# Will this change to a Trainium2 kernel pass its check?

The kernel runs 3 model parts in a row (vith, minicpm2, bitnet) on the 8 cores of one Trainium2 chip. It is written with Tile and Bass and kept as a source tree under src/, which a build step joins into one file. The check builds it, runs it in the instruction-level simulator with the race detector on, and compares the outputs with a reference. The source before the change passes.

## The change

~~~diff
--- a/src/bitnet/chain.py
+++ b/src/bitnet/chain.py
@@ -25,6 +25,7 @@
     yield need("x2")
     yield need("b_wo")
     x1 = yield from oproj.project(env, rings, every, mix.tile, t["b_wo"], s.x2, cols["g_m"])
+    env.done("b_x1")
     yield wait(5.5)
     hid = open_("b_hid", [Landing("b_hidall", [HM, 8, KH * 96])])
     yield need("b_wup")
--- a/src/common/mm.py
+++ b/src/common/mm.py
@@ -2,7 +2,7 @@
 def accumulate(env, ps, pairs, columns, every=4, rank=2):
     first, n = True, 0
     for lhsT, rhs, last in pairs:
-        env.nc.tensor.matmul(ps, lhsT=lhsT, rhs=rhs, start=first, stop=last)
+        env.last_matmul = env.nc.tensor.matmul(ps, lhsT=lhsT, rhs=rhs, start=first, stop=last)
         first, n = False, n + 1
         if n == every and not last:
             yield pe(columns, n, bulk=rank)
--- a/src/common/stream.py
+++ b/src/common/stream.py
@@ -1,5 +1,7 @@
+from concourse import mybir
 from src.common.env import BF16
 RING = 12
+SYNC = mybir.DependencyInfo(mybir.DependencyClass.Sync, mybir.DependencyReason.DATA)
 RATE = 0.2e6
 LATENCY = 2.0
 BYTES = 2
@@ -16,9 +18,8 @@
         self.loads = {}
     def add(self, name, shape, pieces, item=None, slots=1):
         self.loads[name] = (item or name, shape, pieces, slots)
-    def load(self, *names, queue=None):
+    def load(self, *names, paced=False):
         env = self.env
-        engine = queue or env.nc.sync
         tiles = []
         for name in names:
             item, shape, pieces, slots = self.loads.pop(name)
@@ -26,9 +27,14 @@
             sem = self.sems[self.turn % RING]
             self.turn += 1
             moves = pieces(tile)
-            with env.tc.tile_critical(name=f"load_{name}", done={(sem, 16 * len(moves)): [tile[:]]}):
+            if paced:
                 for dst, src in moves:
-                    engine.dma_start(out=dst, in_=src).then_inc(sem, 16)
+                    load = env.nc.sync.dma_start(out=dst, in_=src)
+                    env.tc.add_manual_dep(load.ins, env.last_matmul.ins.name, SYNC, reason="paced load")
+            else:
+                with env.tc.tile_critical(name=f"load_{name}", done={(sem, 16 * len(moves)): [tile[:]]}):
+                    for dst, src in moves:
+                        env.nc.sync.dma_start(out=dst, in_=src).then_inc(sem, 16)
             tiles.append(tile)
             size = BYTES
             for n in shape:
--- a/src/common/weave.py
+++ b/src/common/weave.py
@@ -1,5 +1,5 @@
 from dataclasses import dataclass
-COLUMN = 0.6e-3
+COLUMN = 0.55e-3
 FLOOR = 0.08
 IDLE = 1.5
 @dataclass
--- a/src/minicpm2/chain.py
+++ b/src/minicpm2/chain.py
@@ -3,7 +3,7 @@
 from src.common.weave import need, wait
 from src.minicpm2 import attn, entry, ffn, oproj, qkv
 from src.minicpm2.config import D, KD, KH
-LAG = {"input": {"A": 8.0, "B": 11.0}, "gather": {"0": 6.0, "1": 12.0}, "sum": {"0": 7.0, "1": 12.0}}
+LAG = {"input": {"A": 6.0, "B": 8.0}, "gather": {"0": 5.0, "1": 8.0}, "sum": {"0": 5.0, "1": 9.0}}
 def inputs(env, s, source, rings):
     y0, own = s.y0[source.name], 16 * source.n
     port = env.ports.open(f"m_in{source.name}", [Landing(f"m_hT{source.name}", [128, 8, KD * own])])
@@ -27,7 +27,7 @@
     x1 = yield from oproj.sum_and_norm(env, g, rings, ah, got.tiles, s.mx[int(g.name)], s.cols["m"]["g_m"])
     env.done(f"m_o{g.name}")
     yield wait(LAG["gather"][g.name])
-    yield need("m_wup")
+    env.done(f"hidden_{g.name}")
     hid = yield from ffn.hidden(env, g, rings["mm"], ah.tile, t["m_wgate"], t["m_wup"])
     got = env.ports.open(f"m_part{g.name}", [Landing(f"m_got{g.name}{c}", [128, D]) for c in range(g.n)])
     wd = t["m_wdown"]
--- a/src/schedule.py
+++ b/src/schedule.py
@@ -14,7 +14,7 @@
 from src.common.rope import swap_matrix, table, table_load
 from src.common.stream import Stream
 from src.common.vectors import Vectors
-from src.common.weave import need, weave
+from src.common.weave import need, wait, weave
 from src.minicpm2 import chain as m_chain
 from src.minicpm2 import entry as m_entry
 from src.minicpm2 import loads as m_loads
@@ -44,9 +44,9 @@
         pid = tc.nc.gpsimd.partition_id()
         with tc.manual_schedule():
             program(Env(tc, tc.nc, ins, outs, Arena(BANKS, rehearsal, sbuf, psum, sends), pid))
-def loads(env, s, names):
+def loads(env, s, names, paced=False):
     for name in names:
-        s.tiles[name] = env.stream.load(name)
+        s.tiles[name] = env.stream.load(name, paced=paced)
 def program(env):
     s = SimpleNamespace(tiles={}, y0={}, y1={})
     env.stream = Stream(env)
@@ -64,33 +64,38 @@
     s.cols.update(m=m_loads.vectors(env, s.vecs[1]), b=b_loads.vectors(env, s.vecs[1]))
     s.vecs[1].load()
     table_inputs(env, s)
-    loads(env, s, ["v_rows", "v_wo", "v_wup", "v_wdown"])
+    loads(env, s, ["v_rows", "v_wo", "v_wup", "v_wdown", "m_wqkv", "m_wo", "m_wgate", "m_wup", "m_wdown"])
     s.tables = tables
     env.ports = Ports(env, SECTIONS, env.arena.rehearsal)
     weave(env, [("loads", bulk(env, s)), ("a", express(env, s)), ("b", back(env, s)), ("out", outputs(env, s)), ("cache", cache(env, s))])
 def table_inputs(env, s):
-    s.nat = {n: table_load(env, env.ins[f"minicpm2_{n}"], 512, 32) for n in ("cos", "sin")}
+    s.tab = {n: table_load(env, env.ins[f"minicpm2_{n}"], 512, 32) for n in ("cos", "sin")}
     s.cs = b_rope.load(env)
 def tables(env, s):
     s.vecs[1].turn()
-    s.rope = (table(env, "x.t", "m_cos", s.nat["cos"], 512, 32), table(env, "x.t", "m_sin", s.nat["sin"], 512, 32), swap_matrix(env, "swap32", 32))
+    s.rope = (table(env, "x.t", "m_cos", s.tab["cos"], 512, 32), table(env, "x.t", "m_sin", s.tab["sin"], 512, 32), swap_matrix(env, "swap32", 32))
     s.rot = b_rope.rotation(env, s.cs)
     s.mx = m_entry.homes(env)
     s.mqkv = m_qkv.homes(env)
 def bulk(env, s):
-    yield need("v_qkv")
-    loads(env, s, ["m_wqkv", "m_wo"])
-    yield need("v_attnA")
-    loads(env, s, ["m_wgate", "m_wup", "m_wdown"])
-    yield need("v_oA")
-    loads(env, s, ["b_v", "b_wqkv"])
-    yield need("v_downB")
-    loads(env, s, ["b_wo", "b_wgate"])
-    yield need("qkvB")
-    loads(env, s, ["b_wup"])
+    yield need("up_A")
+    yield wait(2.0)
+    loads(env, s, ["b_v"], paced=True)
+    s.nat = [env.stream.load(f"b_kn{i}", paced=True) for i in range(4)]
+    env.done("b_kn")
+    yield need("up_B")
+    yield wait(2.0)
+    loads(env, s, ["b_wqkv"], paced=True)
+    yield need("qkvA")
+    loads(env, s, ["b_wo"], paced=True)
+    yield need("hidden_0")
+    yield wait(1.0)
+    loads(env, s, ["b_wgate"], paced=True)
     yield need("m_part0")
     s.qblk = b_attn.home(env)
     env.done("b_qblk")
+    yield need("qkvB")
+    loads(env, s, ["b_wup"], paced=True)
     yield need("b_attn")
     loads(env, s, ["b_wd"])
 def express(env, s):
@@ -107,7 +112,7 @@
     yield from m_chain.rest(env, s, G1, Y)
 def outputs(env, s):
     for event, name, y, g, out, half, again in (
-        ("b_in", "y10", s.y1, G0, env.outs[1], 768, 1024), ("b_new", "y0A", s.y0, A, env.outs[0], V_HALF, 0),
+        ("b_in", "y10", s.y1, G0, env.outs[1], 768, 1024), ("b_x1", "y0A", s.y0, A, env.outs[0], V_HALF, 0),
         ("y0B", "y0B", s.y0, B, env.outs[0], V_HALF, 0), ("y11", "y11", s.y1, G1, env.outs[1], 768, 0)):
         yield need(event)
         rows = yield from gather_rows(env, f"rows_{name}", y[g.name], g, half, again)
@@ -116,13 +121,12 @@
             env.done("x2")
         store_rows(env, rows, out, g, half)
 def cache(env, s):
-    yield need("v_oB")
+    yield need("b_kn")
     s.kT = b_cache.home(env)
-    nat = [env.stream.load(f"b_kn{i}") for i in range(4)]
     for i in range(12):
         yield need(f"b_kn{i}")
-        yield b_cache.turn(env, "z", s.kT, nat[i], i)
+        yield b_cache.turn(env, "z", s.kT, s.nat[i], i)
         if i < 8:
-            nat.append(env.stream.load(f"b_kn{i + 4}"))
+            s.nat.append(env.stream.load(f"b_kn{i + 4}", paced=True))
     env.done("b_kT")
 
--- a/src/vith/chain.py
+++ b/src/vith/chain.py
@@ -4,7 +4,7 @@
 from src.common.weave import Pause, need, wait
 from src.vith import attn, ffn, ln_in, oproj, qkv
 from src.vith.config import D, GROUPS, KD, KH, MY_HEADS, SCALE
-LAG = {"gather": {"A": 8.0, "B": 10.0}, "sum": {"A": 9.0, "B": 11.0}}
+LAG = {"gather": {"A": 6.0, "B": 8.0}, "sum": {"A": 6.5, "B": 9.0}}
 def prologue(env, s):
     t, cols = s.tiles, s.cols["v"]
     out, hTs, hs = qkv.homes(env), [env.arena.tile("v_hT", [128, KD, g.width], slots=2) for g in GROUPS], []
@@ -43,6 +43,7 @@
     base2 = yield from oproj.sum_and_norm(env, g, rings, ah, got.tiles, s.base, t["v_rows"][:, 1, :], cols)
     env.done(f"v_o{g.name}")
     yield wait(LAG["gather"][g.name])
+    env.done(f"up_{g.name}")
     hid = yield from ffn.up(env, g, rings["mm"], ah.tile, t["v_wup"], cols["bup"])
     got = env.ports.open(f"v_part{g.name}", [Landing(f"v_got{g.name}{c}", [128, D]) for c in range(g.n)])
     wd = t["v_wdown"]
~~~

## Review

The change adds a paced path in src/common/stream.py that drops tile_critical and the ring semaphore and adds a manual dependency on a matmul. What do the lines of Stream, its semaphores and its event bookkeeping look like before the change?

~~~text
$ cat -n src/common/stream.py | sed -n '1,60p'
1	from src.common.env import BF16
2	RING = 12
3	RATE = 0.2e6
4	LATENCY = 2.0
5	BYTES = 2
6	def columns(tile, src, parts):
7	    n = src.shape[-1] // parts
8	    last = (slice(None),) * (len(src.shape) - 1)
9	    return [(tile[(*last, slice(i * n, (i + 1) * n))], src[(*last, slice(i * n, (i + 1) * n))]) for i in range(parts)]
10	class Stream:
11	    def __init__(self, env):
12	        self.env = env
13	        self.sems = [env.tc.alloc_semaphore(f"stream{i}") for i in range(RING)]
14	        self.turn = 0
15	        self.free = 0.0
16	        self.loads = {}
17	    def add(self, name, shape, pieces, item=None, slots=1):
18	        self.loads[name] = (item or name, shape, pieces, slots)
19	    def load(self, *names, queue=None):
20	        env = self.env
21	        engine = queue or env.nc.sync
22	        tiles = []
23	        for name in names:
24	            item, shape, pieces, slots = self.loads.pop(name)
25	            tile = env.arena.tile(item, shape, BF16, slots)
26	            sem = self.sems[self.turn % RING]
27	            self.turn += 1
28	            moves = pieces(tile)
29	            with env.tc.tile_critical(name=f"load_{name}", done={(sem, 16 * len(moves)): [tile[:]]}):
30	                for dst, src in moves:
31	                    engine.dma_start(out=dst, in_=src).then_inc(sem, 16)
32	            tiles.append(tile)
33	            size = BYTES
34	            for n in shape:
35	                size *= n
36	            self.free = max(self.free, env.now) + size / RATE
37	            env.done(name, self.free + LATENCY)
38	        return tiles if len(names) > 1 else tiles[0]
~~~

Stream.load takes one of 12 ring semaphores per load, increments it by 16 for each piece, and publishes the event at a modelled time. What order of loads and weave does src/schedule.py set before the change?

~~~text
$ cat -n src/schedule.py | sed -n '1,80p'
1	from types import SimpleNamespace
2	from src.bitnet import attn as b_attn
3	from src.bitnet import cache as b_cache
4	from src.bitnet import chain as b_chain
5	from src.bitnet import entry as b_entry
6	from src.bitnet import loads as b_loads
7	from src.bitnet import rope as b_rope
8	from src.common.arena import Arena
9	from src.common.consts import Consts
10	from src.common.env import Env
11	from src.common.exchange import Ports, plan_sections
12	from src.common.output import gather_rows, store_rows
13	from src.common.rehearsal import Ghost, Rehearsal
14	from src.common.rope import swap_matrix, table, table_load
15	from src.common.stream import Stream
16	from src.common.vectors import Vectors
17	from src.common.weave import need, weave
18	from src.minicpm2 import chain as m_chain
19	from src.minicpm2 import entry as m_entry
20	from src.minicpm2 import loads as m_loads
21	from src.minicpm2 import qkv as m_qkv
22	from src.minicpm2.config import G0, G1
23	from src.vith import chain as v_chain
24	from src.vith import loads as v_loads
25	from src.vith.config import A, B
26	from src.vith.config import HALF as V_HALF
27	BANKS = {
28	    "x.mm": [0, 1], "x.s": [2], "x.t": [3], "y.mm": [4, 5], "y.s": [6], "y.t": [7],
29	    "xy.mm": [0, 1, 4, 5], "xy.s": [2, 6], "xy.t": [3, 7], "z": [6],
30	    "warm": [0, 1],
31	}
32	X = {"mm": "x.mm", "s": "x.s", "t": "x.t"}
33	SHOW = False
34	SECTIONS = [4, 4, 4, 4, 4, 4]
35	Y = {"mm": "y.mm", "s": "y.s", "t": "y.t"}
36	def emit(tc, ins, outs):
37	    ghost, rehearsal = Ghost(), Rehearsal()
38	    program(Env(ghost, ghost, ins, outs, Arena(BANKS, rehearsal), 0))
39	    sends = plan_sections(rehearsal, SECTIONS)
40	    if SHOW:
41	        print("MODEL", [(k, round(t, 1)) for k, (t, _), _ in rehearsal.sends], {k: round(v, 1) for k, v in rehearsal.events.items()})
42	        print("IDLE", round(sum(i[1] for i in rehearsal.idle), 1), [(round(t, 1), round(d, 1), who) for t, d, who in rehearsal.idle if d > 1.5])
43	    with tc.sbuf_pool(name="arena", bufs=1) as sbuf, tc.psum_pool(name="banks", bufs=1) as psum:
44	        pid = tc.nc.gpsimd.partition_id()
45	        with tc.manual_schedule():
46	            program(Env(tc, tc.nc, ins, outs, Arena(BANKS, rehearsal, sbuf, psum, sends), pid))
47	def loads(env, s, names):
48	    for name in names:
49	        s.tiles[name] = env.stream.load(name)
50	def program(env):
51	    s = SimpleNamespace(tiles={}, y0={}, y1={})
52	    env.stream = Stream(env)
53	    v_loads.add(env)
54	    m_loads.add(env)
55	    b_loads.add(env)
56	    env.consts = Consts(env)
57	    s.vecs = (Vectors(env, "early", env.nc.scalar), Vectors(env, "late", env.nc.gpsimd))
58	    s.cols = {"v": v_loads.early_vectors(env, s.vecs[0])}
59	    s.vecs[0].load()
60	    env.consts.more(env)
61	    loads(env, s, ["v_x0", "v_wk", "v_x1", "v_wq", "v_x2", "v_wv", "v_x3"])
62	    s.tiles["v_xown"] = v_loads.own_rows(env)
63	    s.cols["v"].update(v_loads.vectors(env, s.vecs[1]))
64	    s.cols.update(m=m_loads.vectors(env, s.vecs[1]), b=b_loads.vectors(env, s.vecs[1]))
65	    s.vecs[1].load()
66	    table_inputs(env, s)
67	    loads(env, s, ["v_rows", "v_wo", "v_wup", "v_wdown"])
68	    s.tables = tables
69	    env.ports = Ports(env, SECTIONS, env.arena.rehearsal)
70	    weave(env, [("loads", bulk(env, s)), ("a", express(env, s)), ("b", back(env, s)), ("out", outputs(env, s)), ("cache", cache(env, s))])
71	def table_inputs(env, s):
72	    s.nat = {n: table_load(env, env.ins[f"minicpm2_{n}"], 512, 32) for n in ("cos", "sin")}
73	    s.cs = b_rope.load(env)
74	def tables(env, s):
75	    s.vecs[1].turn()
76	    s.rope = (table(env, "x.t", "m_cos", s.nat["cos"], 512, 32), table(env, "x.t", "m_sin", s.nat["sin"], 512, 32), swap_matrix(env, "swap32", 32))
77	    s.rot = b_rope.rotation(env, s.cs)
78	    s.mx = m_entry.homes(env)
79	    s.mqkv = m_qkv.homes(env)
80	def bulk(env, s):
~~~

Which events gate each old load in the lines of src/schedule.py after line 80?

~~~text
$ cat -n src/schedule.py | sed -n '80,135p'
80	def bulk(env, s):
81	    yield need("v_qkv")
82	    loads(env, s, ["m_wqkv", "m_wo"])
83	    yield need("v_attnA")
84	    loads(env, s, ["m_wgate", "m_wup", "m_wdown"])
85	    yield need("v_oA")
86	    loads(env, s, ["b_v", "b_wqkv"])
87	    yield need("v_downB")
88	    loads(env, s, ["b_wo", "b_wgate"])
89	    yield need("qkvB")
90	    loads(env, s, ["b_wup"])
91	    yield need("m_part0")
92	    s.qblk = b_attn.home(env)
93	    env.done("b_qblk")
94	    yield need("b_attn")
95	    loads(env, s, ["b_wd"])
96	def express(env, s):
97	    yield from v_chain.prologue(env, s)
98	    yield from v_chain.chain(env, s, A, X)
99	    yield from m_chain.inputs(env, s, A, X)
100	    yield from m_chain.rest(env, s, G0, X)
101	    yield from b_chain.chain(env, s, X)
102	def back(env, s):
103	    yield need("v_qkv")
104	    yield from v_chain.chain(env, s, B, Y)
105	    yield from m_chain.inputs(env, s, B, Y)
106	    yield need("qkvA")
107	    yield from m_chain.rest(env, s, G1, Y)
108	def outputs(env, s):
109	    for event, name, y, g, out, half, again in (
110	        ("b_in", "y10", s.y1, G0, env.outs[1], 768, 1024), ("b_new", "y0A", s.y0, A, env.outs[0], V_HALF, 0),
111	        ("y0B", "y0B", s.y0, B, env.outs[0], V_HALF, 0), ("y11", "y11", s.y1, G1, env.outs[1], 768, 0)):
112	        yield need(event)
113	        rows = yield from gather_rows(env, f"rows_{name}", y[g.name], g, half, again)
114	        if again:
115	            s.x2 = b_entry.residual(env, rows)
116	            env.done("x2")
117	        store_rows(env, rows, out, g, half)
118	def cache(env, s):
119	    yield need("v_oB")
120	    s.kT = b_cache.home(env)
121	    nat = [env.stream.load(f"b_kn{i}") for i in range(4)]
122	    for i in range(12):
123	        yield need(f"b_kn{i}")
124	        yield b_cache.turn(env, "z", s.kT, nat[i], i)
125	        if i < 8:
126	            nat.append(env.stream.load(f"b_kn{i + 4}"))
127	    env.done("b_kT")
~~~

Stream.load places each tile through env.arena.tile with an item name and a slot count. How does src/common/arena.py allocate and reuse tiles, and does it set addresses by hand?

~~~text
$ cat -n src/common/arena.py | sed -n '1,80p'
1	from random import Random
2	from concourse import mybir
3	from src.common.env import BF16, F32
4	from src.common.rehearsal import Ghost
5	CAPACITY = 212800
6	ALIGN = 32
7	BANK = 2048
8	def size_of(note):
9	    n = mybir.dt.size(note["dtype"])
10	    for d in note["shape"][1:]:
11	        n *= d
12	    return -(-n // ALIGN) * ALIGN
13	def items_of(notes):
14	    items = {}
15	    for n in notes:
16	        key, size = (n["name"], n["slot"]), size_of(n)
17	        old = items.get(key, (0, n["first"], n["last"]))
18	        items[key] = (max(size, old[0]), min(n["first"], old[1]), max(n["last"], old[2]))
19	    return [(k, *v) for k, v in items.items()]
20	def place(notes, tries=400):
21	    items = items_of(notes)
22	    span = max(i[3] for i in items)[0]
23	    best = None
24	    for n in range(tries):
25	        rng = Random(n)
26	        life, noise = (n % 8) / 4, 0.0 if n < 8 else 0.6
27	        weight = lambda i: i[1] * (1 + life * (i[3][0] - i[2][0]) / span) * (1 + noise * rng.random())
28	        offsets, failed = place_in_order(sorted(items, key=lambda i: (-weight(i), i[0])))
29	        if not failed:
30	            return offsets
31	        best = failed if best is None or failed[1] < best[1] else best
32	    key, size, first, last = best
33	    raise AssertionError(f"arena: no room for {key} ({size} bytes, {first}..{last}): {crowd(items, first, last)}")
34	def place_in_order(items):
35	    done, offsets = [], {}
36	    for key, size, first, last in items:
37	        at = 0
38	        for start, end, f, l in sorted(done):
39	            if f <= last and first <= l and start < at + size and at < end:
40	                at = end
41	        if at + size > CAPACITY:
42	            return None, (key, size, first, last)
43	        done.append((at, at + size, first, last))
44	        offsets[key] = at
45	    return offsets, None
46	def crowd(items, first, last):
47	    moments = sorted({i[2] for i in items if first <= i[2] <= last} | {first})
48	    total, when = max((sum(i[1] for i in items if i[2] <= t <= i[3]), t) for t in moments)
49	    alive = sorted(((i[1], i[0][0]) for i in items if i[2] <= when <= i[3]), reverse=True)
50	    return f"{total} bytes at {when}: {alive[:24]}"
51	class Arena:
52	    def __init__(self, rings, rehearsal, sbuf=None, psum=None, sends=()):
53	        self.rings, self.sbuf, self.psum = rings, sbuf, psum
54	        self.rehearsal = None if sbuf else rehearsal
55	        self.offsets = place(rehearsal.tiles) if sbuf else None
56	        self.sends, self.landings = sends, rehearsal.landings
57	        self.turns = {}
58	    def tile(self, name, shape, dtype=BF16, slots=1):
59	        if self.rehearsal:
60	            return self.rehearsal.tile(name, shape, dtype, slots)
61	        turn = self.turns[name] = self.turns.get(name, -1) + 1
62	        return self.sbuf.tile(shape, dtype, name=name, tag=f"{name}_{turn}", offset=self.offsets[name, turn % slots])
63	    def small(self, width=1, dtype=F32):
64	        return self.tile("small", [128, width], dtype, slots=48)
65	    def bank(self, ring, shape, dtype=F32):
66	        if self.rehearsal:
67	            return Ghost(None, list(shape))
68	        turn = self.turns[ring] = self.turns.get(ring, -1) + 1
69	        bank = self.rings[ring][turn % len(self.rings[ring])]
70	        return self.psum.tile(shape, dtype, name=f"ps_{ring}", tag=f"ps_{ring}_{turn}", offset=bank * BANK)
~~~

The paced DMA sits on nc.sync outside any critical section, so other DMA starts and the event names matter. Which lines of src start DMAs, use matmul, and publish or need events?

~~~text
$ grep -rnE 'dma_start|env\.done\(|need\(|tensor\.matmul' src
src/minicpm2/chain.py:13:    yield need("m_wqkv")
src/minicpm2/chain.py:15:    env.done(f"qkv{source.name}")
src/minicpm2/chain.py:19:    yield need("m_wo")
src/minicpm2/chain.py:28:    env.done(f"m_o{g.name}")
src/minicpm2/chain.py:30:    yield need("m_wup")
src/minicpm2/chain.py:35:    env.done(f"m_part{g.name}")
src/minicpm2/chain.py:38:    env.done(f"y1{g.name}")
src/minicpm2/attn.py:16:                nc.tensor.matmul(ps[:], lhsT=qk[p0 : p0 + 64, j, m * P : (m + 1) * P], rhs=keys, start=True, stop=False)
src/minicpm2/attn.py:17:                nc.tensor.matmul(ps[:, m * P : n], lhsT=env.consts.ident[:], rhs=env.consts.mask[:], start=False, stop=True)
src/minicpm2/qkv.py:15:        nc.tensor.matmul(sw[:], lhsT=swap[:], rhs=raw[:], start=True, stop=True)
src/minicpm2/entry.py:17:        nc.sync.dma_start(out=x[lo, 0:FROM], in_=y0[lo, :])
src/minicpm2/entry.py:18:        nc.sync.dma_start(out=x[lo, FROM:HALF], in_=y0[hi, 0 : HALF - FROM])
src/minicpm2/entry.py:19:        nc.sync.dma_start(out=x[hi, 0:512], in_=y0[hi, HALF - FROM : FROM])
src/minicpm2/entry.py:20:        nc.sync.dma_start(out=x[hi, 512:HALF], in_=y0[lo, 0:256])
src/schedule.py:81:    yield need("v_qkv")
src/schedule.py:83:    yield need("v_attnA")
src/schedule.py:85:    yield need("v_oA")
src/schedule.py:87:    yield need("v_downB")
src/schedule.py:89:    yield need("qkvB")
src/schedule.py:91:    yield need("m_part0")
src/schedule.py:93:    env.done("b_qblk")
src/schedule.py:94:    yield need("b_attn")
src/schedule.py:103:    yield need("v_qkv")
src/schedule.py:106:    yield need("qkvA")
src/schedule.py:112:        yield need(event)
src/schedule.py:116:            env.done("x2")
src/schedule.py:119:    yield need("v_oB")
src/schedule.py:123:        yield need(f"b_kn{i}")
src/schedule.py:127:    env.done("b_kT")
src/common/mm.py:5:        env.nc.tensor.matmul(ps, lhsT=lhsT, rhs=rhs, start=first, stop=last)
src/common/output.py:18:        env.nc.sync.dma_start(out=out[group.tokens, cols], in_=buf[:, cols])
src/common/stream.py:31:                    engine.dma_start(out=dst, in_=src).then_inc(sem, 16)
src/common/stream.py:37:            env.done(name, self.free + LATENCY)
src/common/weave.py:17:def need(event):
src/common/rope.py:12:    env.nc.gpsimd.dma_start(out=nat[:], in_=src.rearrange("(c p) f -> p c f", p=P))
src/common/vectors.py:20:            self.queue.dma_start(out=out, in_=src)
src/common/env.py:40:            self.nc.tensor.matmul(ps[:], lhsT=self.consts.ident[:], rhs=self.consts.zeros[:], start=True, stop=True)
src/common/own.py:13:                env.nc.tensor.matmul(ps[64 * g : 64 * g + 64, :], lhsT=env.consts.sel[:, 48 - OWN * c : 112 - OWN * c], rhs=parts[j][:, c0 : c0 + width], start=j == 0, stop=j == group.n - 1)
src/common/attend.py:26:                nc.tensor.matmul(o[:], lhsT=pT[:, c, :], rhs=values(c), start=c == 0, stop=c == n - 1)
src/common/norms.py:5:        env.nc.tensor.matmul(ps[:], lhsT=env.consts.fold[:], rhs=part, start=i == 0, stop=i == len(parts) - 1)
(65 lines in all)
~~~

The old load passes through tile_critical with a done mapping, and the new paced one through add_manual_dep. Where in lib/concourse are these two functions, DependencyInfo and DependencyReason defined?

~~~text
$ grep -rnE 'def add_manual_dep|def tile_critical|class DependencyInfo|class DependencyReason|class DependencyClass|def manual_schedule|manual_dep' lib/concourse
(library or docs, not printed)
~~~

The declaration of add_manual_dep is at line 675 of lib/concourse/tile_rust.pyi. Does add_manual_dep put the wait on its first argument?

~~~text
$ cat -n lib/concourse/tile_rust.pyi | sed -n '650,725p'
(library or docs, not printed)
~~~

Five m loads now follow eleven v loads on a 12-semaphore ring in program. What do the docs say about tile_critical with done and reusing its semaphore?

~~~text
$ grep -rnE 'done=|tile_critical' docs
(library or docs, not printed)
~~~

The matches point to docs/trainium-docs/programming-models/02-tile.md, from line 118 on, for critical sections without and with done. What do they say of values shared on one semaphore when two sections are unordered?

~~~text
$ cat -n docs/trainium-docs/programming-models/02-tile.md | sed -n '118,180p'
(library or docs, not printed)
~~~

Lines 147 to 159 of 02-tile.md say, for a semaphore listed in done=, that its values are counted afresh in each section and that this core's increments are held until the section before has its full count, so the ring orders its own reuse among the loads that keep tile_critical. The removed wait on v_oB held back the cache turns on ring z, and z and y.s both use bank 6. Where do banks get taken and which lines yield?

~~~text
$ grep -rnE 'bank\(|"[xyz]*\.?[smt]"|yield pe|yield Pause|accumulate\(' src
src/minicpm2/chain.py:10:    yield from entry.norm_gather(env, source, rings, port, y0, s.cols["m"]["g_a"])
src/minicpm2/chain.py:27:    x1 = yield from oproj.sum_and_norm(env, g, rings, ah, got.tiles, s.mx[int(g.name)], s.cols["m"]["g_m"])
src/minicpm2/attn.py:25:        ps = env.arena.bank(rings["t"], [n, group.width], BF16)
src/minicpm2/attn.py:29:    yield Pause(cost=0.1 + 0.1 * group.n, wait=0.5)
src/minicpm2/ffn.py:12:        gate = env.arena.bank(ring, [HM, n])
src/minicpm2/ffn.py:13:        yield from accumulate(env, gate[:], over(KD, lambda k: wgate[:, k, cols], lambda k: four[:, :, k, :]), n, rank=3 if group.c0 else 2)
src/minicpm2/ffn.py:17:        up = env.arena.bank(ring, [HM, n])
src/minicpm2/ffn.py:18:        yield from accumulate(env, up[:], over(KD, lambda k: wup[:, k, cols], lambda k: four[:, :, k, :]), n, rank=3 if group.c0 else 2)
src/minicpm2/qkv.py:14:        sw = env.arena.bank(rings["s"], [P, n])
src/minicpm2/qkv.py:21:            pv = env.arena.bank(rings["t"], [P, source.n, DH], BF16)
src/minicpm2/qkv.py:28:        ps = env.arena.bank(rings["mm"], [P, n])
src/minicpm2/qkv.py:29:        yield from accumulate(env, ps[:], over(KD, lambda k: w[:, k, j * P : (j + 1) * P], lambda k: four[:, :, k, :]), n)
src/minicpm2/qkv.py:34:            yield pe(n)
src/minicpm2/qkv.py:37:    yield pe(n)
src/minicpm2/entry.py:30:    rs = inv_sqrt(env, combine(env, rings["t"], [stats[:, 0:1], stats[:, 1:2]])[:], 1.0 / D)
src/minicpm2/entry.py:34:    view = turned(turn_own(env, rings["t"], h, FROM), source)
src/minicpm2/oproj.py:17:    rs = inv_sqrt(env, combine(env, rings["t"], stats)[:], 1.0 / D)
src/minicpm2/oproj.py:21:    view = turned(turn_own(env, rings["t"], h, HALF), group)
src/schedule.py:28:    "x.mm": [0, 1], "x.s": [2], "x.t": [3], "y.mm": [4, 5], "y.s": [6], "y.t": [7],
src/schedule.py:29:    "xy.mm": [0, 1, 4, 5], "xy.s": [2, 6], "xy.t": [3, 7], "z": [6],
src/schedule.py:32:X = {"mm": "x.mm", "s": "x.s", "t": "x.t"}
src/schedule.py:35:Y = {"mm": "y.mm", "s": "y.s", "t": "y.t"}
src/schedule.py:76:    s.rope = (table(env, "x.t", "m_cos", s.nat["cos"], 512, 32), table(env, "x.t", "m_sin", s.nat["sin"], 512, 32), swap_matrix(env, "swap32", 32))
src/common/mm.py:2:def accumulate(env, ps, pairs, columns, every=4, rank=2):
src/common/mm.py:8:            yield pe(columns, n, bulk=rank)
src/common/mm.py:10:    yield pe(columns, n, bulk=rank, vec=0.1 + columns * 1e-3)
src/common/partials.py:10:            ps = env.arena.bank(ring, [P, n1 - n0])
src/common/partials.py:11:            yield from accumulate(env, ps[:], over(kn, lambda j: side(j, c), lambda j: w(j, n0, n1)), n1 - n0, rank=rank)
src/common/arena.py:65:    def bank(self, ring, shape, dtype=F32):
src/common/rope.py:19:    ps = env.arena.bank(ring, [P, n, P], BF16)
src/common/vectors.py:23:        ps = env.arena.bank("x.t", [P, P], BF16)
src/common/env.py:38:        ps = self.arena.bank("warm", [P, 512])
src/common/own.py:9:        ps = env.arena.bank(ring, [P, width])
src/common/own.py:15:        yield pe(width, 2 * group.n)
src/common/own.py:19:    ps = env.arena.bank(ring, [P, nb, P], BF16)
src/common/attend.py:11:            s = env.arena.bank(rings["mm"], [P, unit[1] * P])
src/common/attend.py:18:            pT = turn_probs(env, rings["t"], f"{name}_pT", probs, u[1])
src/common/attend.py:24:            o = env.arena.bank(rings["s"], [P, dh])
src/common/attend.py:31:        yield Pause(cost=cost, vec=0.4 + 0.33 * n, heavy=i < len(units) + 1)
src/common/softmax.py:15:    ps = env.arena.bank(ring, [P, n, P], BF16)
(76 lines in all)
~~~

The cache thread now waits for b_kn in place of v_oB, so its PSUM use in bank 6 may start earlier. Which bank and yields does src/bitnet/cache.py use in one turn?

~~~text
$ cat -n src/bitnet/cache.py | sed -n '1,50p'
1	from src.common.env import BF16, P
2	from src.common.weave import pe
3	from src.bitnet.config import KVH, PAIRS
4	def home(env):
5	    return env.arena.tile("b_kT", [P, PAIRS, 130])
6	def turn(env, ring, kT, nat, b):
7	    ps = env.arena.bank(ring, [P, KVH, P], BF16)
8	    for h in range(KVH):
9	        env.nc.tensor.transpose(ps[:, h, :], nat[:, h, :], env.consts.ident[:])
10	    env.copy(kT[:, b * KVH : (b + 1) * KVH, 0:P], ps[:])
11	    return pe(P, KVH, bulk=4)
~~~

The cache turn takes bank 6, transposes and copies without a yield inside. Does src/common/attend.py hold a ring s or ring mm bank across a yield, where z or warm could take it?

~~~text
$ cat -n src/common/attend.py | sed -n '1,40p'
1	from src.common.env import ACT, P
2	from src.common.softmax import exp_rows, inverse, turn_probs
3	from src.common.weave import Pause
4	def attend(env, name, rings, units, dh):
5	    nc = env.nc
6	    exped, turned = None, None
7	    for i in range(len(units) + 2):
8	        cost, unit = 0.0, units[i] if i < len(units) else None
9	        started = None
10	        if unit:
11	            s = env.arena.bank(rings["mm"], [P, unit[1] * P])
12	            unit[0](s)
13	            started = (unit, *exp_rows(env, f"{name}_probs", s[:], unit[1] * P))
14	            cost += 0.07 * unit[1]
15	        before, turned = turned, None
16	        if exped:
17	            u, probs, total = exped
18	            pT = turn_probs(env, rings["t"], f"{name}_pT", probs, u[1])
19	            turned = (u, total, pT)
20	            cost += 0.07 * u[1]
21	        if before:
22	            (_, n, values, out), total, pT = before
23	            rinv = inverse(env, total)
24	            o = env.arena.bank(rings["s"], [P, dh])
25	            for c in range(n):
26	                nc.tensor.matmul(o[:], lhsT=pT[:, c, :], rhs=values(c), start=c == 0, stop=c == n - 1)
27	            nc.scalar.activation(out(), o[:], ACT.Copy, scale=rinv[:])
28	            cost += 0.06 * n
29	        exped = started
30	        n = unit[1] if unit else 1
31	        yield Pause(cost=cost, vec=0.4 + 0.33 * n, heavy=i < len(units) + 1)
~~~

Lines 24 to 31 of attend.py read the o bank before the only yield, and lines 11 to 13 of attend.py read the score bank by exp_rows likewise, so z or warm cannot cut into it there. Does the changed kernel pass the check?

## Verdict

1. The change moves the five m loads from bulk into program, ahead of the weave, moves most b loads out of tile_critical onto ordinary nc.sync DMAs with a Sync dependency on the last accumulate matmul, starts the cache at b_kn, moves rows_y0A to b_x1 and shortens the lags.
2. Ring: the m loads now follow eleven v loads directly, so the twelfth semaphore is passed. For a semaphore listed in done=, 02-tile.md lines 147 and 157 count values per section and hold this core's increments until the section before has its full count. The ring point is closed.
3. Paced loads: tile_rust.pyi lines 671 to 673 put the wait of a Sync dependency on its first instruction, here the DMA, with some exceptions, none of which names an nc.sync DMA that waits for a matmul, and the named matmul is traced earlier, so a cycle is unlikely. DependencyReason.DATA was not read.
4. Bank 6: cache.py lines 7 to 10 and attend.py lines 24 to 31 finish their bank between yields. The swap bank at minicpm2/qkv.py line 14 was not read to its end; open, likely harmless.
5. Events: up_A, up_B, qkvA, hidden_0, m_part0 and qkvB are published by threads a and b without a need on later loads. The events are closed against a weave stall.
6. Memory weighs most: m weights lie beside v weights earlier, while b_wup comes later. The b shapes were not read, so the 212800 bytes stay open; likely they suffice. Passing is likeliest.

Forecast: passes.

## The check

~~~text
tile_stack_vith_minicpm2_bitnet.py: 45 modules, 1538 lines
Relative error of output 0 in the simulator: 3.750e-03
Relative error of output 1 in the simulator: 4.217e-03
Relative error of output 2 in the simulator: 7.161e-03
1 passed
~~~

## What the pass rests on

The check passed with relative errors below 0.008 on the three outputs, so bank 6, the reuse of the ring and SBUF room held. The cache lines reuse the b_kn bytes in rotation, now through paced loads. How many slots and which item does src/bitnet/loads.py give to the b_kn loads?

~~~text
$ cat -n src/bitnet/loads.py | sed -n '1,40p'
1	from src.common.env import P
2	from src.common.stream import columns
3	from src.bitnet.config import HM, KD, KVH, MY_HID, PAIRS, QH
4	def slotted(src, t):
5	    moves = []
6	    slots = src.rearrange("(r f) n -> r f n", f=320)
7	    pairs = src.rearrange("(q s f) n -> q s f n", s=2, f=320)
8	    for j in range(2):
9	        moves += columns(t[:, 0:16, :].rearrange("p (r j) n -> p r j n", j=2)[:, :, j, :], slots[:, j * P : (j + 1) * P, :].rearrange("r p n -> p r n"), 3)
10	        moves += columns(t[64 * j : 64 * j + 64, 16:20, :], pairs[:, j, 256:320, :].rearrange("q p n -> p q n"), 2)
11	    return moves
12	def add(env):
13	    ins, s = env.ins, env.stream
14	    cache = lambda n, b: ins[f"bitnet_{n}_past"][3 * b : 3 * b + 3].rearrange("b h s e -> s (b h) e")
15	    for b in range(12):
16	        s.add(f"b_kn{b}", [P, KVH, P], lambda t, b=b: [(t[:], ins["bitnet_k_past"][b].rearrange("h s e -> s h e"))], item="b_kn", slots=4)
17	    s.add("b_v", [P, PAIRS, P], lambda t: [(t[:, 15 * b : 15 * b + 15, :], cache("v", b)) for b in range(4)])
18	    s.add("b_wqkv", [P, KD, 480], lambda t: [
19	        (t[:, :, c0:c1], ins[f"bitnet_w_{n}"].rearrange("(k p) n -> p k n", p=P)) for n, c0, c1 in (("q", 0, 320), ("k", 320, 400), ("v", 400, 480))])
20	    s.add("b_wo", [P, QH, 320], lambda t: columns(t, ins["bitnet_w_o"].rearrange("(k p) n -> p k n", p=P), 2))
21	    for n in ("gate", "up"):
22	        s.add(f"b_w{n}", [P, 20, MY_HID], lambda t, n=n: slotted(ins[f"bitnet_w_{n}"], t))
23	    s.add("b_wd", [HM, 32, 320], lambda t: columns(t, ins["bitnet_w_down"].rearrange("(k p) n -> p k n", p=HM), 2))
24	def vectors(env, vecs):
25	    g_a, g_m = vecs.add(env.ins["bitnet_g_a"][:]), env.ins["bitnet_g_m"]
26	    first = vecs.used
27	    vecs.add(g_m[0:256])
28	    vecs.add(g_m[256:320], 64)
29	    vecs.add_at(first + 2, 64, g_m[256:320])
30	    return dict(g_a=g_a, g_m=vecs.cols[:, first : first + 3])
~~~

The b_kn tiles and the landings in the arena are placed at explicit offsets by arena.py line 62. What do the docs say of a tile that takes the bytes of an earlier tile while that tile is used later in the traced order?

~~~text
$ grep -rnE 'offset=|waiting for tile slot|still (in use|live)|released (tile|when)|last use' docs/trainium-docs/programming-models/02-tile.md
(library or docs, not printed)
~~~

The changed source now stands in src. Which lines of the changed schedule.py hold the cache thread, with the order of b_cache.turn and the load of the fifth tile onward?

~~~text
$ cat -n src/schedule.py | sed -n '76,134p'
76	    s.rope = (table(env, "x.t", "m_cos", s.tab["cos"], 512, 32), table(env, "x.t", "m_sin", s.tab["sin"], 512, 32), swap_matrix(env, "swap32", 32))
77	    s.rot = b_rope.rotation(env, s.cs)
78	    s.mx = m_entry.homes(env)
79	    s.mqkv = m_qkv.homes(env)
80	def bulk(env, s):
81	    yield need("up_A")
82	    yield wait(2.0)
83	    loads(env, s, ["b_v"], paced=True)
84	    s.nat = [env.stream.load(f"b_kn{i}", paced=True) for i in range(4)]
85	    env.done("b_kn")
86	    yield need("up_B")
87	    yield wait(2.0)
88	    loads(env, s, ["b_wqkv"], paced=True)
89	    yield need("qkvA")
90	    loads(env, s, ["b_wo"], paced=True)
91	    yield need("hidden_0")
92	    yield wait(1.0)
93	    loads(env, s, ["b_wgate"], paced=True)
94	    yield need("m_part0")
95	    s.qblk = b_attn.home(env)
96	    env.done("b_qblk")
97	    yield need("qkvB")
98	    loads(env, s, ["b_wup"], paced=True)
99	    yield need("b_attn")
100	    loads(env, s, ["b_wd"])
101	def express(env, s):
102	    yield from v_chain.prologue(env, s)
103	    yield from v_chain.chain(env, s, A, X)
104	    yield from m_chain.inputs(env, s, A, X)
105	    yield from m_chain.rest(env, s, G0, X)
106	    yield from b_chain.chain(env, s, X)
107	def back(env, s):
108	    yield need("v_qkv")
109	    yield from v_chain.chain(env, s, B, Y)
110	    yield from m_chain.inputs(env, s, B, Y)
111	    yield need("qkvA")
112	    yield from m_chain.rest(env, s, G1, Y)
113	def outputs(env, s):
114	    for event, name, y, g, out, half, again in (
115	        ("b_in", "y10", s.y1, G0, env.outs[1], 768, 1024), ("b_x1", "y0A", s.y0, A, env.outs[0], V_HALF, 0),
116	        ("y0B", "y0B", s.y0, B, env.outs[0], V_HALF, 0), ("y11", "y11", s.y1, G1, env.outs[1], 768, 0)):
117	        yield need(event)
118	        rows = yield from gather_rows(env, f"rows_{name}", y[g.name], g, half, again)
119	        if again:
120	            s.x2 = b_entry.residual(env, rows)
121	            env.done("x2")
122	        store_rows(env, rows, out, g, half)
123	def cache(env, s):
124	    yield need("b_kn")
125	    s.kT = b_cache.home(env)
126	    for i in range(12):
127	        yield need(f"b_kn{i}")
128	        yield b_cache.turn(env, "z", s.kT, s.nat[i], i)
129	        if i < 8:
130	            s.nat.append(env.stream.load(f"b_kn{i + 4}", paced=True))
131	    env.done("b_kT")
~~~

Line 48 of 02-tile.md says that the first write to a tile placed with offset= is held until the last use of those tiles that were written on the same bytes before it, and src/bitnet/loads.py line 16 gives b_kn four slots. Moved loads, lags and rows_y0A change planned lives. Does exchange.py line 101 carry that plan?

The changed loads, lags and send order move lifetimes, and the arena packs bytes again. Line 101 of src/common/exchange.py starts a landing's planned life no later than section entry, where the tile is really made. Without it, a landing likely gets bytes of tiles still used after that entry. The entry then waits for their last use, while those uses likely wait for sends traced behind the entry, so the tile slots should wait on each other for ever.

~~~diff
--- a/src/common/exchange.py
+++ b/src/common/exchange.py
@@ -98,7 +98,7 @@
     for n in sizes:
         for _, _, notes in rehearsal.sends[start : start + n]:
             for note in notes:
-                note["first"] = min(note["first"], entry)
+                note["first"] = min(note["first"], note["first"])
         start += n
         entry = rehearsal.sends[start - 1 - EARLY][1]
     return [k for k, _, _ in rehearsal.sends]
~~~

The build likely stops with a deadlock in Tile's scheduler, naming a tile slot or release, because a landing made at section entry shares bytes with a tile used later; no outputs should be compared.

~~~text
tile_stack_vith_minicpm2_bitnet.py: 45 modules, 1538 lines
E   concourse.bass_interp.DeadlockException: Deadlock detected!
E   Tile ps_xy.t_370 (needed by I-371, InstMatmult from src/vith/ln_in.py:21) is waiting for a slot of tag 'ps_xy.t_2' of pool 'banks' (bufs=1); live tiles on the bytes of that tag's free slots: ps_xy.t_344.
E   Tile v_gotoA1_278 (needed by I-284, InstRemoteDMABroadcastHostgenTriggerAnt from src/common/exchange.py:76) is waiting for a slot of tag 'v_gotoA1_0' of pool 'arena' (bufs=1); live tiles on the bytes of that tag's free slots: v_wk_149.
E   Tile v_gotoB0_279 (needed by I-284, InstRemoteDMABroadcastHostgenTriggerAnt from src/common/exchange.py:76) is waiting for a slot of tag 'v_gotoB0_0' of pool 'arena' (bufs=1); live tiles on the bytes of that tag's free slots: v_gotoA0_277.
E   Tile v_gotoB1_280 (needed by I-284, InstRemoteDMABroadcastHostgenTriggerAnt from src/common/exchange.py:76) is waiting for a slot of tag 'v_gotoB1_0' of pool 'arena' (bufs=1); live tiles on the bytes of that tag's free slots: v_wk_149.
E   If tiles on the same bytes must be live at the same time, give one of them other bytes, for example with offset= or a larger ring window.
Core 0 deadlocked waiting for tile slot ps_xy.t_370 (space=PSUM, bytes=262144, tag=Some("ps_xy.t_2_banks_98")) in I-371
Core 0 deadlocked waiting for tile slot v_gotoA1_278 (space=SB, bytes=327680, tag=Some("v_gotoA1_0_arena_95")) in I-284
Core 0 deadlocked waiting for tile slot v_gotoB0_279 (space=SB, bytes=327680, tag=Some("v_gotoB0_0_arena_95")) in I-284
Core 0 deadlocked waiting for tile slot v_gotoB1_280 (space=SB, bytes=327680, tag=Some("v_gotoB1_0_arena_95")) in I-284
(cores stuck: [0]; every core's waits and its program are in check.log)
1 failed
~~~

## Why

The changed kernel passed, and the second run shows one thing that this pass rests on: line 101 of src/common/exchange.py sets the planned first moment of an arena landing no later than its section's entry, and the arena chooses offsets from these lives. With that line neutralised in the changed kernel, Tile's scheduler deadlocked at the build: among others, v_gotoA1 and v_gotoB1 waited for bytes of v_wk, and v_gotoB0 for bytes of v_gotoA0. The change leaves that line alone, and the runs do not isolate what makes the paced loads, the early m loads, the cache start at b_kn or the move of rows_y0A safe.

Read before the verdict: src/common/stream.py:1-60, src/schedule.py:1-80, src/schedule.py:80-135, src/common/arena.py:1-80, lib/concourse/tile_rust.pyi:650-725, docs/trainium-docs/programming-models/02-tile.md:118-180, src/bitnet/cache.py:1-50, src/common/attend.py:1-40.
